# Will this change to a Trainium2 kernel pass its check?

The kernel runs 3 model parts in a row (starcoder3, gmlpb, pe) on the 8 cores of one Trainium2 chip. It is written with Tile and Bass and kept as a source tree under src/, which a build step joins into one file. The check builds it, runs it in the instruction-level simulator with the race detector on, and compares the outputs with a reference. The source before the change passes.

## The change

~~~diff
--- a/src/common/exchange.py
+++ b/src/common/exchange.py
@@ -4,6 +4,7 @@
 ALL = [list(range(8))]
 LANES = 6
 ROOT_TOTAL = 96
+LOCAL_MOST = 128
 class Exchange:
     def __init__(self, tc, pool):
         self.tc, self.pool, self.n = tc, pool, 0
@@ -42,22 +43,33 @@
     def scatter(self, name, out, in_, pattern, after=(), **sizes):
         return self._send(name, out, in_, after, sizes, rearrange=pattern)
     def to_root(self, name, out_of, in_, after=()):
+        return self._direct(name, lambda rank: [(0, out_of(rank), in_)], ROOT_TOTAL, after)
+    def to_group(self, name, parts_of, after=()):
+        near = lambda rank: [(4 * (rank // 4) + r, out, in_) for out, in_ in parts_of(rank) for r in range(4)]
+        return self._direct(name, near, None, after)
+    def _direct(self, name, sends_of, total, after):
         arrived = Count(self.tc, "x_" + name)
         i, lane = self._lane()
         self.pool.wait(*after)
-        engines = {}
+        local, arrivals = {}, [0] * 8
         for arm in self.pool.e.switch_core_id():
-            rank = arm.logical % 8
-            phys = logical_to_physical_core_id(arm.logical - rank, arm.node_id_4)
-            root, mask = CoreAddress.from_physical(phys), get_dma_mask_from_physical(arm.pa.phys, phys)
-            assert engines.setdefault(rank, mask) == mask
-            self.pool.e.remote_dma(out_of(rank), in_, arrived.sem, lane.sem, root.pnc, root.rid, mask)
-            n = 16 - mask.bit_count()
-            if n:
-                self.pool.e.nop().then_inc(lane.sem, n)
-            if rank:
-                self.pool.e.nop().then_inc(arrived.sem, ROOT_TOTAL)
-        assert sum(m.bit_count() for m in engines.values()) == ROOT_TOTAL
-        self.last[i] = self.read = lane.expect(16)
-        return arrived.expect(ROOT_TOTAL)
+            rank, base = arm.logical % 8, arm.logical - arm.logical % 8
+            engines = 0
+            for to, out, in_ in sends_of(rank):
+                phys = logical_to_physical_core_id(base + to, arm.node_id_4)
+                peer, mask = CoreAddress.from_physical(phys), get_dma_mask_from_physical(arm.pa.phys, phys)
+                self.pool.e.remote_dma(out, in_, arrived.sem, lane.sem, peer.pnc, peer.rid, mask)
+                engines += mask.bit_count()
+                if rank not in local:
+                    arrivals[to] += mask.bit_count()
+            local[rank] = engines
+            most = LOCAL_MOST if total is None else 16
+            if engines < most:
+                self.pool.e.nop().then_inc(lane.sem, most - engines)
+            if total and rank:
+                self.pool.e.nop().then_inc(arrived.sem, total)
+        total = total or arrivals[0]
+        assert all(a == total or not a for a in arrivals), arrivals
+        self.last[i] = self.read = lane.expect(most)
+        return arrived.expect(total)
 
--- a/src/common/rope.py
+++ b/src/common/rope.py
@@ -18,7 +18,7 @@
     done = pe.mark(last)
     wide.give(i, done)
     dve.wait(done)
-    mark = dve.mark(dve.e.tensor_copy(out, half(ps)[:, : tiles * 128]))
+    mark = dve.mark(dve.e.tensor_copy(out.rearrange("f (p t) -> f t p", t=tiles), half(ps)[:, : tiles * 128].rearrange("f (t p) -> f t p", t=tiles)))
     ring.give(b, mark)
     return mark
 def apply(s, rot, rot_ready, q, ready, cos, sin, tables, out, ring, temps):
--- a/src/gmlp/order.py
+++ b/src/gmlp/order.py
@@ -12,17 +12,17 @@
         enter.project(s, b, big)
         if b == 0:
             win0_over = (s.pe, s.pe.n)
-            pos.turn(s, 0, ring, s.act)
+        pos.turn(s, b, ring, s.act)
         enter.send_side(s, b)
         if b == 0:
-            plan.load_wout1(s, 0, s.m["sv"])
+            plan.load_win1(s, (2,), s.m["sv"])
         else:
-            eplan.load(s, ("w_o",), s.m["sv"])
+            eplan.load(s, ("w_q",), s.m["sv"])
         fill(s, 3)
         gate.mix(s, b, big)
         if b == 0:
-            pos.turn(s, 1, ring, s.act)
-            plan.load_wout1(s, 1, s.m["gate"])
+            plan.load_win1(s, (3,), s.m["gate"])
+            plan.load_rest1(s)
             down.pull(s, 0, 4, 1)
         fill(s, 1 if b == 0 else 2)
         out = (s.gX, s.y1)[b]
@@ -31,10 +31,11 @@
             down.own(s, 0, 4, 1)
             down.send_rows(s, 0)
             s.sp.wait(win0_over, (s.pe, s.pe.n))
-            eplan.load(s, ("w_k", "w_q", "w_v"), None)
+            eplan.load(s, ("w_k",), None)
         x = out
+    eplan.load(s, ("w_v",), s.m["gate"])
     gate.send(s, ready[0])
-    eplan.load(s, ("w_up", "w_down"), s.m["gate"])
+    eplan.load(s, ("w_o", "w_up", "w_down"), s.m["all1", 0])
     eplan.load_scales(s)
     s.m["block1_over"] = [(s.pe, s.pe.n), (s.dve, s.dve.n), (s.act, s.act.n)]
 
--- a/src/gmlp/plan.py
+++ b/src/gmlp/plan.py
@@ -36,13 +36,14 @@
     s.m["gsbs"] = []
     for b in (0, 1):
         s.m["gsbs"] += [st.load(s.gs[b], ins[N + f"g_s{b}"].partition_broadcast(128)), st.load(s.bs[b], ins[N + f"b_s{b}"].partition_broadcast(128))]
-    s.m["win", 1] = st.slices(s.win[1], rows(ins[N + "w_in1"]), 1)
-def load_wout1(s, part, after):
-    k = slice(6 * part, 6 * part + 6)
+    load_win1(s, (0, 1), None)
+def load_win1(s, ks, after):
     s.sp.wait(after)
-    s.m.setdefault(("wout", 1), []).append(s.stream.load(s.wout[1][:, k], rows(s.ins[N + "w_out1"])[:, k]))
-    if part == 0:
-        s.m["wpos", 1] = s.stream.load(s.wpos_raw, rows(s.ins[N + "w_pos1"]), s.m["pos_turned", 0])
-    else:
-        s.m["bin", 1] = _rows(s, s.rows_c, s.ins[N + "b_in1"])
+    w = rows(s.ins[N + "w_in1"])
+    for k in ks:
+        s.m.setdefault(("win", 1), []).append(s.stream.load(s.win[1][:, k : k + 1], w[:, k : k + 1]))
+def load_rest1(s):
+    s.m["bin", 1] = _rows(s, s.rows_c, s.ins[N + "b_in1"])
+    s.m["wpos", 1] = s.stream.load(s.wpos_raw, rows(s.ins[N + "w_pos1"]), s.m["pos_turned", 0])
+    s.m["wout", 1] = s.stream.slices(s.wout[1], rows(s.ins[N + "w_out1"]), 6)
 
--- a/src/main.py
+++ b/src/main.py
@@ -3,7 +3,7 @@
 _8 = ("core_a", "core_b", "hbm")
 def input_shard_spec():
     s, p = "starcoder3_", "pe_"
-    spec = {s + n: (None, _8) for n in ("w_q", "w_o", "w_up")}
+    spec = {s + n: (None, _8) for n in ("w_q", "w_k", "w_v", "w_o", "w_up")}
     spec |= {s + n: ("core_a",) for n in ("b_k", "b_v")}
     spec |= {s + n: (_8,) for n in ("b_q", "b_o", "g_m", "b_m", "b_up")}
     spec[s + "w_down"] = (_8, None)
--- a/src/pe/plan.py
+++ b/src/pe/plan.py
@@ -36,7 +36,7 @@
     s.esmall, s.eln = q.take("esmall", [128, 4, TILES], F32), q.take("eln", [128, TILES, 8], F32)
 def load_early(s, after):
     st, ins = s.stream, s.ins
-    s.m["etab"] = [st.load(r, ins[N + n].rearrange("(t p) w -> p t w", p=128), after) for n, r in zip(("cos", "sin"), s.eraw)]
+    s.m["etab"] = [st.load(r, ins[N + n].rearrange("(p t) w -> p t w", p=128), after) for n, r in zip(("cos", "sin"), s.eraw)]
     s.m["ebo"] = st.load(s.ebo, ins[N + "b_o"].unsqueeze(0))
     s.m["ebd"] = st.load(s.rows_c[96:97, :], ins[N + "b_down"].unsqueeze(0))
 def load(s, names, after):
--- a/src/schedule.py
+++ b/src/schedule.py
@@ -33,6 +33,7 @@
     vectors.place(s, g)
     s.cos, s.sin = g.take("cos", [128, 640]), g.take("sin", [128, 640])
     s.eps, s.bq_scaled = g.take("eps", [128, 1], F32), g.take("bq_scaled", [128, 3], F32)
+    s.ga, s.ba = g.take("ga", [128, 24]), g.take("ba", [128, 24])
     early = s.early = region(s, "A")
     s.wide = Ring([early.take(f"wide{i}", [128, 5, 128]) for i in range(2)])
     s.raw_tables = [early.take(n + "_raw", [128, 5, 64]) for n in ("cos", "sin")]
--- a/src/star/first.py
+++ b/src/star/first.py
@@ -7,37 +7,31 @@
     f, b, d = region(s, "F"), region(s, "B"), region(s, "D")
     s.x = Ring([f.take(f"xin{i}", [128, D]) for i in range(4)])
     s.wq = b.take("wq", [128, 24, 384])
-    s.wk, s.wv = s.early.take("wk", [128, 24, 256]), s.early.take("wv", [128, 24, 256])
+    s.wk, s.wv = s.early.take("wk", [128, 24, 32]), s.early.take("wv", [128, 24, 32])
     s.hT = (d.take("hTa", [128, 24, 384]), d.take("hTb", [128, 24, 256]))
     s.x80 = region(s, "D", 18432).take("x80", [80, D])
     s.ln_small = s.early.take("ln_small", [80, 48], F32)
     s.ln_all = s.early.take("ln_all", [128, TILES, 2], F32)
-    s.ga, s.ba = s.early.take("ga", [128, 24]), s.early.take("ba", [128, 24])
 def load_first(s):
-    x = s.ins[N + "x"]
-    count = Count(s.tc, "x80")
+    x, count = s.ins[N + "x"], Count(s.tc, "x80")
     for i in range(TILES):
         e, pid = ((s.sp, s.pid["sp"]), (s.act, s.pid["act"]))[i % 2]
         s.m["x80"] = count.add(e.e.dma_start(out=s.x80[16 * i : 16 * i + 16, :], in_=x[s.ds(pid * 16 + 128 * i, 16), :]), 16)
-    s.m["x"], s.m["wq"], s.m["wkv"] = {}, [], []
+    s.m["x"], s.m["wq"] = {}, []
     for t in range(3):
         _load_x(s, t)
+    by_partition = lambda n: s.ins[N + n].rearrange("(p k) n -> p k n", p=128)
+    s.m["wkv"] = [s.stream.load(t, by_partition(n)) for t, n in ((s.wk, "w_k"), (s.wv, "w_v"))]
 def load_rest(s):
     s.sp.wait(s.m["ln_all"])
-    _load_w(s, 0)
-    _load_w(s, 1)
-    for t in (3, 4):
-        _load_x(s, t)
-        _load_w(s, t - 1)
+    for g in range(4):
+        k = slice(6 * g, 6 * g + 6)
+        s.m["wq"] += [s.stream.load(s.wq[:, k], s.ins[N + "w_q"].rearrange("(p k) n -> p k n", p=128)[:, k])] * 6
+        if g in (1, 2):
+            _load_x(s, g + 2)
 def _load_x(s, t):
     i, slot, free = s.x.open()
     s.m["x"][t] = (i, slot, s.stream.load(slot, s.ins[N + "x"][t * 128 : (t + 1) * 128, :], free))
-def _load_w(s, g):
-    k = slice(6 * g, 6 * g + 6)
-    by_partition = lambda n: s.ins[N + n].rearrange("(p k) n -> p k n", p=128)[:, k]
-    marks = [s.stream.load(t[:, k], by_partition(n)) for t, n in ((s.wk, "w_k"), (s.wv, "w_v"))]
-    s.m["wkv"] += [marks] * 6
-    s.m["wq"] += [s.stream.load(s.wq[:, k], by_partition("w_q"))] * 6
 def stats(s):
     dve, act, sm = s.dve, s.act, s.ln_small
     dve.wait(s.m["x80"])
--- a/src/star/norm2.py
+++ b/src/star/norm2.py
@@ -4,7 +4,7 @@
 from src.common.kit import F32, ALU
 from src.common.plan import region
 from src.common.vectors import col
-from src.star.config import N, CHUNKS, TILES, D
+from src.star.config import N, TILES, D
 def place(s):
     t = region(s, "G", 2304, 2304 + 2560)
     s.norm_st = t.take("norm_st", [128, TILES, 2], F32)
@@ -12,8 +12,7 @@
     s.norm_c = [t.take(f"norm_c{i}", [128, 7], F32) for i in range(TILES)]
     s.hn = Ring([t.take(f"hn{i}", [128, 384]) for i in range(2)])
     s.hown = [s.g.take(f"hown{i}", [128, 3, 128]) for i in range(TILES)]
-    d = region(s, "D")
-    s.h2 = [d.take(f"h2_{c}", [128, 8, 3, n * 128]) for c, (_, n) in enumerate(CHUNKS)]
+    s.h2 = region(s, "D").take("h2", [128, TILES, 8, 3, 128])
 def send_stats(s, t):
     s.m["stats", t] = s.exchange.gather(f"st{t}", s.norm_got[t], s.norm_st[:, t], "R p t -> S p R t", [s.m["x2", t]])
 def normalise(s, t):
@@ -35,8 +34,6 @@
     for m in range(3):
         mark = s.dve.mark(s.dve.e.tensor_scalar(s.hown[t][:, m], half(ps)[:, m * 128 : (m + 1) * 128], col(s, N + "g_m", m), col(s, N + "b_m", m), ALU.mult, ALU.add))
     ring.give(b, mark)
-    c, (f, _) = next((i, x) for i, x in enumerate(CHUNKS) if x[0] <= t < x[0] + x[1])
-    out = s.h2[c][:, :, :, (t - f) * 128 : (t - f + 1) * 128]
-    s.m["h2", t] = s.exchange.gather(f"h{t}", out, s.hown[t], "R p h t -> S p R h t", [mark])
+    s.m["h2", t] = s.exchange.gather(f"h{t}", s.h2[:, t], s.hown[t], "R p h t -> S p R h t", [mark])
     s.m["h_read"] = [*s.m.get("h_read", []), s.exchange.read]
 
--- a/src/star/order.py
+++ b/src/star/order.py
@@ -8,10 +8,10 @@
 def front(s):
     B = s.banks.ring
     s.m["eps"] = s.dve.mark(s.dve.e.memset(s.eps, 1e-5))
+    first.load_first(s)
     _small_loads(s)
     s.act.wait(s.m["eps"])
     s.act.e.activation(s.ln_small[:, 47:48], s.eps[:80], ACT.Sqrt)
-    first.load_first(s)
     vectors.load(s)
     consts.build(s)
     s.turn_ring = B(5, 6, 7)
@@ -20,6 +20,7 @@
         s.m["tables"] = rope.table(s, raw, s.m["tables_raw"], 5, 64, True, s.wide, s.turn_ring, o)
     for t in range(3):
         first.normalise(s, t)
+    qkv.own_weights(s)
     for t in range(3):
         first.turn(s, t)
     vectors.turn(s, s.turn_ring)
@@ -28,13 +29,13 @@
     first.gain(s, 0)
     accs = [B(j).take(s.pe) for j in range(4)]
     for k in range(24):
-        if k % 6 == 0:
-            qkv.own_weights(s, k // 6)
         qkv.chunk(s, 0, k, accs)
         if k in (4, 10):
             t = 3 if k == 4 else 4
             first.normalise(s, t)
             first.turn(s, t)
+    out.load(s, s.pid["sp"])
+    up.load(s, [s.m["tables"], s.m["ln_read"], s.m["wkv_own"], (s.dve, s.m["xn", 4][1])])
     s.m["rows_gone"] = [(s.dve, s.dve.n), (s.pe, s.pe.n)]
     first.gain(s, 1, 4)
     qkv.send_kv(s, 0, *accs[3], B(3))
@@ -44,8 +45,6 @@
     accs = B(0, 1)
     s.score_ring, s.flip_ring, s.mix_ring = B(2, 3, 4), B(5, 6), B(7)
     qkv.send_kv(s, 1, *next(qkv.block(s, 1, None, accs)), accs)
-    out.load(s, s.pid["sp"])
-    up.load(s, [s.m["tables"], s.m["ln_read"], *s.m["rows_gone"], s.m["acc", 0, 2], s.m["kv", 1]])
     units = _units(s)
     for j in range(3):
         for acc in qkv.block(s, 1, j, accs):
@@ -66,7 +65,7 @@
     for t, n in ((s.ga, "g_a"), (s.ba, "b_a")):
         raw.add(s.act.e.dma_start(out=t, in_=s.ins[N + n].rearrange("(p k) -> p k", p=128)), 16)
     for t, n in zip(s.raw_tables, ("cos", "sin")):
-        s.m["tables_raw"] = raw.add(s.act.e.dma_start(out=t, in_=s.ins[N + n].rearrange("(t p) w -> p t w", p=128)), 16)
+        s.m["tables_raw"] = raw.add(s.act.e.dma_start(out=t, in_=s.ins[N + n].rearrange("(p t) w -> p t w", p=128)), 16)
 def _units(s):
     for u in range(18):
         if u < 15:
--- a/src/star/qkv.py
+++ b/src/star/qkv.py
@@ -13,25 +13,22 @@
     s.rope_a, s.rope_b = (Ring([g.take(f"rope_{n}{i}", [128, 384]) for i in range(2)]) for n in "ab")
     s.x2s = region(s, "G", at).take("x2s", [80, 8, 384])
     c = region(s, "B", 18432)
-    s.wkv_own = c.take("wkv_own", [128, 24, 4, 16])
+    s.wkv_own = c.take("wkv_own", [128, 24, 64])
     s.kv_own = [c.take(f"kv_own{p}", [128, n // 2]) for p, (_, n) in enumerate(PASSES)]
-    s.kv_all = [c.take(f"kv_all{p}", [128, 8, n // 2]) for p, (_, n) in enumerate(PASSES)]
-def own_weights(s, g):
-    k = slice(6 * g, 6 * g + 6)
-    s.dve.wait(*s.m["wkv"][6 * g])
+    s.kv_all = [c.take(f"kv_all{p}", [128, 2, 2, n // 2]) for p, (_, n) in enumerate(PASSES)]
+def own_weights(s):
+    s.dve.wait(*s.m["wkv"])
     for i, w in enumerate((s.wk, s.wv)):
-        own = w[:, k].rearrange("p k (g c) -> p k g c", g=2)[:, :, :, s.ds(s.pid["dve"] * 16, 16)]
-        mark = s.dve.mark(s.dve.e.tensor_copy(s.wkv_own[:, k, 2 * i : 2 * i + 2], own))
-    s.m["wkv_own"] = [*s.m.get("wkv_own", []), *[mark] * 6]
+        s.m["wkv_own"] = s.dve.mark(s.dve.e.tensor_copy(s.wkv_own[:, :, 32 * i : 32 * i + 32], w))
 def _kv(s, p, k, ps):
     n = PASSES[p][1] // 2
-    w = s.wkv_own[:, k].rearrange("p a c -> p (a c)")
+    w = s.wkv_own[:, k]
     for h in range(2):
         last = s.pe.e.matmul(ps[64 * h : 64 * h + 64, :n], lhsT=w, rhs=s.hT[p][:, k, h * n : (h + 1) * n], start=k == 0, stop=k == 23)
     return last
 def chunk(s, p, k, accs):
     pe = s.pe
-    pe.wait(s.m["h", p][k], s.m["wkv_own"][k], s.m["wq"][k])
+    pe.wait(s.m["h", p][k], s.m["wkv_own"], s.m["wq"][k])
     n = PASSES[p][1]
     last = _kv(s, p, k, accs[3][1])
     if k == 23:
@@ -59,18 +56,19 @@
     s.dve.wait(s.m["kv", p])
     mark = s.dve.mark(s.dve.e.tensor_copy(s.kv_own[p], ps[:, :n]))
     ring.give(i, mark)
-    s.m["kv_all", p] = s.exchange.gather(f"kv{p}", s.kv_all[p], s.kv_own[p], "R (b p) t -> S (R p) b t", [mark], p=16)
+    def parts_of(rank):
+        to = slice(32 * (rank % 4), 32 * (rank % 4) + 32)
+        return [(s.kv_all[p][to, v, h], s.kv_own[p][64 * h + 32 * v : 64 * h + 32 * v + 32, :]) for v in range(2) for h in range(2)]
+    s.m["kv_all", p] = s.exchange.to_group(f"kv{p}", parts_of, [mark])
     s.m["kv_read", p] = s.exchange.read
 def receive_kv(s, p):
     act, (t0, n) = s.act, PASSES[p]
     act.wait(s.m["kv_all", p], s.m["vec"])
-    every = s.kv_all[p].rearrange("p (h v g) t -> p h v g t", h=2, v=2)
-    group = s.ds(s.pid["act"] // 4, 1)
+    whole = s.kv_all[p].rearrange("p v h t -> p v (h t)")
     slot, k = s.rope_s.take(act)
-    cut = lambda ap: ap.rearrange("p (h t) -> p h t", h=2)
-    mark = act.mark(act.e.activation(cut(k[:, :n]), every[:, :, 0, group].squeeze(2), ACT.Identity, bias=col(s, N + "b_k"), scale=1.0))
+    mark = act.mark(act.e.activation(k[:, :n], whole[:, 0], ACT.Identity, bias=col(s, N + "b_k"), scale=1.0))
     s.m["raw_qk", p, None] = (slot, k, mark)
-    s.m["vT", p] = act.mark(act.e.activation(cut(s.vT[:, t0 : t0 + n]), every[:, :, 1, group].squeeze(2), ACT.Identity, bias=col(s, N + "b_v"), scale=1.0))
+    s.m["vT", p] = act.mark(act.e.activation(s.vT[:, t0 : t0 + n], whole[:, 1], ACT.Identity, bias=col(s, N + "b_v"), scale=1.0))
 def evacuate(s, p, j, i, ps, ring):
     n, act = PASSES[p][1], s.act
     act.wait(s.m["acc", p, j], s.m["vec"])
--- a/src/star/up.py
+++ b/src/star/up.py
@@ -16,7 +16,7 @@
     pe.wait(*(s.m["h2", t] for t in range(f, f + n)))
     for k in range(24):
         pe.wait(s.m["wu"][k])
-        last = pe.e.matmul(ps[:, :w], lhsT=s.wu[:, k, m * 128 : (m + 1) * 128], rhs=s.h2[c][:, k // 3, k % 3], start=k == 0, stop=k == 23)
+        last = pe.e.matmul(ps[:, :w], lhsT=s.wu[:, k, m * 128 : (m + 1) * 128], rhs=s.h2[:, f : f + n, k // 3, k % 3], start=k == 0, stop=k == 23)
     done = pe.mark(last)
     act.wait(done)
     s.m["hid", c] = act.mark(act.e.activation(s.hid[:, m, t0 : t0 + w], ps[:, :w], ACT.Gelu_apprx_tanh, bias=col(s, N + "b_up", m), scale=1.0))
~~~

## Review

The diff rewrites to_root in src/common/exchange.py into _direct and adds to_group, with local, arrivals and LOCAL_MOST counts. How do _lane, _send, last and read order the lanes, and which increments do the lane and arrival semaphores get?

~~~text
$ cat -n src/common/exchange.py | sed -n '1,64p'
1	from concourse.replica_groups import CoreAddress, get_dma_mask_from_physical, logical_to_physical_core_id
2	from src.common.clock import Count
3	from src.common.kit import ALU
4	ALL = [list(range(8))]
5	LANES = 6
6	ROOT_TOTAL = 96
7	class Exchange:
8	    def __init__(self, tc, pool):
9	        self.tc, self.pool, self.n = tc, pool, 0
10	        self.lanes = [Count(tc, f"sent{i}") for i in range(LANES)]
11	        self.last, self.reads = [None] * LANES, []
12	    def _lane(self):
13	        i = self.n % LANES
14	        self.n += 1
15	        self.pool.wait(self.last[i])
16	        return i, self.lanes[i]
17	    def _send(self, name, out, in_, after, sizes, **form):
18	        arrived = Count(self.tc, "x_" + name)
19	        barrier = {} if self.n else dict(bir_kernel_barrier=ALL)
20	        i, lane = self._lane()
21	        self.pool.wait(*after)
22	        self.pool.e.remote_dma_broadcast_einops(out, in_, arrived.sem, lane.sem, sizes=sizes or None, **form, **barrier)
23	        self.last[i] = self.read = lane.expect(self.pool.e.remote_dma_broadcast_local_sem_inc)
24	        return arrived.expect(16)
25	    def signal(self, name, after=()):
26	        arrived = Count(self.tc, "x_" + name)
27	        i, lane = self._lane()
28	        self.pool.wait(*after)
29	        ins = self.pool.e.remote_sem_update_broadcast(arrived.sem, lane.sem).ins
30	        self.last[i] = lane.expect(ins.local_sem_inc())
31	        return arrived.expect(ins.remote_sem_inc())
32	    def pull(self, name, out, in_, pattern, ready, **sizes):
33	        read = Count(self.tc, "x_" + name)
34	        i, lane = self._lane()
35	        self.pool.wait(ready)
36	        ins = self.pool.e.remote_dma_broadcast_einops(out, in_, read.sem, lane.sem, reduce=pattern, op=ALU.add, sizes=sizes or None).ins
37	        self.last[i] = lane.expect(self.pool.e.remote_dma_broadcast_local_sem_inc)
38	        self.reads.append(read.expect(ins.remote_sem_inc()))
39	        return self.last[i], self.reads[-1]
40	    def gather(self, name, out, in_, pattern, after=(), **sizes):
41	        return self._send(name, out, in_, after, sizes, repeat=pattern)
42	    def scatter(self, name, out, in_, pattern, after=(), **sizes):
43	        return self._send(name, out, in_, after, sizes, rearrange=pattern)
44	    def to_root(self, name, out_of, in_, after=()):
45	        arrived = Count(self.tc, "x_" + name)
46	        i, lane = self._lane()
47	        self.pool.wait(*after)
48	        engines = {}
49	        for arm in self.pool.e.switch_core_id():
50	            rank = arm.logical % 8
51	            phys = logical_to_physical_core_id(arm.logical - rank, arm.node_id_4)
52	            root, mask = CoreAddress.from_physical(phys), get_dma_mask_from_physical(arm.pa.phys, phys)
53	            assert engines.setdefault(rank, mask) == mask
54	            self.pool.e.remote_dma(out_of(rank), in_, arrived.sem, lane.sem, root.pnc, root.rid, mask)
55	            n = 16 - mask.bit_count()
56	            if n:
57	                self.pool.e.nop().then_inc(lane.sem, n)
58	            if rank:
59	                self.pool.e.nop().then_inc(arrived.sem, ROOT_TOTAL)
60	        assert sum(m.bit_count() for m in engines.values()) == ROOT_TOTAL
61	        self.last[i] = self.read = lane.expect(16)
62	        return arrived.expect(ROOT_TOTAL)
~~~

Lines 12 to 31 and 44 to 62 show that a lane waits for last[i] before reuse, and that line 19 gives bir_kernel_barrier only to a _send with n equal to 0. The kv exchange now goes through _direct, which carries no barrier. Which exchanges, waits and marks surround the kv ones?

~~~text
$ grep -rnE 'exchange\.|Exchange\(|kernel_barrier|kv_read|h_read|x2s|"wkv|rows_gone|ln_read|ln_all"' src
src/pe/mlp.py:32:        s.m["egot", j] = s.exchange.scatter(f"edn{j}", s.egot[:48, :, j * 512 : (j + 1) * 512], s.epart[:, :, j * 512 : (j + 1) * 512], "R (S p) i f -> S (i p) R f", marks)
src/pe/mlp.py:39:        dve.wait(mark, s.m["elm"], s.m["ex2s"], *s.m["down_over"])
src/pe/mlp.py:43:        marks.append(dve.mark(dve.e.tensor_tensor(s.y2[:, js], s.y2[:, js], s.ex2s.rearrange("p R f -> p (R f)")[:, js], ALU.add)))
src/pe/mlp.py:45:    s.m["all2"] = s.exchange.to_root("y2", lambda rank: out[rank], s.y2, marks)
src/pe/plan.py:12:    s.ehT, s.eh2, s.ex2s = a.take("ehT", [128, 8, T]), a.take("eh2", [128, 8, T]), a.take("ex2s", [48, 8, 128])
src/pe/attend.py:34:    s.m["emixall"] = s.exchange.gather("emix", s.emixall, s.emix, "R p t -> S p R t", [s.m["emix", h] for h in (0, 1)])
src/pe/out.py:26:    s.m["est"] = s.exchange.gather("est", s.egot_st, s.est, "R p i t -> S p R i t", [s.m["ex2", t] for t in range(TILES)])
src/pe/out.py:28:    s.m["ex2s"] = s.exchange.scatter("ex2", s.ex2s, s.ex2, "R (S p) i f -> S (i p) R f", [s.m["ex2", t] for t in range(TILES)])
src/pe/out.py:42:    s.m["eh2"] = s.exchange.gather("eh", s.eh2, s.ehown, "R p t -> S p R t", [mark])
src/schedule.py:50:    s.pool.wait(*s.exchange.last, *s.exchange.reads)
src/common/state.py:17:        self.exchange = Exchange(tc, self.pool)
src/common/exchange.py:19:        barrier = {} if self.n else dict(bir_kernel_barrier=ALL)
src/gmlp/pos.py:12:        clock.wait(done, s.m["residual_sent"], s.m["h_read"])
src/gmlp/gate.py:30:    s.m["gate"] = s.exchange.scatter(f"gate{b}", s.gate, s.mixed, "R (S p) i f -> S (i p) R f", marks)
src/gmlp/gate.py:31:    s.m["mixed_free"] = [s.exchange.read]
src/gmlp/gate.py:64:        s.m["all1", first] = s.exchange.gather(f"y1_{first}", out, in_, "R (i p) f -> S (R p) i f", [ready], p=16)
src/gmlp/enter.py:58:    s.m["sv"] = s.exchange.scatter(f"sv{b}", s.sv, v, "R (i p) (S f) -> S (R p) i f", [done], p=16)
src/gmlp/enter.py:59:    s.m["v_sent"] = s.exchange.read
src/star/down.py:21:    s.m["x2s"] = s.exchange.scatter("x2", s.x2s, s.x2, "R (S p) i f -> S (i p) R f", [s.m["x2", t] for t in range(TILES)])
src/star/down.py:22:    s.m["residual_sent"] = s.exchange.read
src/star/down.py:24:    x = s.x2s.rearrange("p R f -> p (R f)")
src/star/down.py:25:    s.dve.wait(s.m["x2s"], s.m["bd80"])
src/star/down.py:45:    s.m["ready", g, t0] = s.exchange.signal(f"rdy{g}_{t0}", [m for (_, t), m in s.m["partial", g].items() if t0 <= t < t0 + n])
src/star/down.py:48:    done, read = s.exchange.pull(f"dn{g}_{t0}", s.red[g][16 * t0 : 16 * (t0 + n)], s.part[g][:, t0 : t0 + n], "R (S p) i f -> S (i p) f", s.m["ready", g, t0])
src/star/down.py:55:    x = s.x2s.rearrange("p R f -> p (R f)")
src/star/down.py:62:    s.m["got", j] = s.exchange.scatter(f"dn{j}", s.got[:, :, at], s.part[2][:, :, at], "R (S p) i f -> S (i p) R f", [*marks, after])
src/star/down.py:65:    res = (s.c["ident"][:80, :80], s.x2s.rearrange("p R f -> p (R f)")[:, js], s.m["x2b"])
src/star/down.py:74:    s.m["all0", g] = s.exchange.to_root(f"y0_{g}", lambda rank: out[rank], s.y0[:, f * 512 : (f + w) * 512], s.m["y0", g])
src/star/first.py:14:    s.ln_all = s.early.take("ln_all", [128, TILES, 2], F32)
src/star/first.py:22:    s.m["x"], s.m["wq"], s.m["wkv"] = {}, [], []
src/star/first.py:26:    s.sp.wait(s.m["ln_all"])
src/star/first.py:39:    s.m["wkv"] += [marks] * 6
src/star/first.py:53:    s.m["ln_all"] = s.exchange.gather("ln", s.ln_all, sm[:, 36:38], "R (i p) c -> S (R p) i c", [ready], p=16)
src/star/first.py:54:    s.m["ln_read"] = s.exchange.read
src/star/first.py:57:    dve.wait(s.m["ln_all"], loaded)
src/star/norm2.py:18:    s.m["stats", t] = s.exchange.gather(f"st{t}", s.norm_got[t], s.norm_st[:, t], "R p t -> S p R t", [s.m["x2", t]])
src/star/norm2.py:40:    s.m["h2", t] = s.exchange.gather(f"h{t}", out, s.hown[t], "R p h t -> S p R h t", [mark])
src/star/norm2.py:41:    s.m["h_read"] = [*s.m.get("h_read", []), s.exchange.read]
src/star/order.py:38:    s.m["rows_gone"] = [(s.dve, s.dve.n), (s.pe, s.pe.n)]
src/star/order.py:48:    up.load(s, [s.m["tables"], s.m["ln_read"], *s.m["rows_gone"], s.m["acc", 0, 2], s.m["kv", 1]])
(51 lines in all)
~~~

The grep shows src/star/first.py line 53 as the ln gather, ahead of the kv sends if stats comes before them; that order is not yet shown. The diff moves out.load, up.load and qkv.own_weights in src/star/order.py. What is the whole program order there, and which weight loads and readers surround the moved ones?

~~~text
$ cat -n src/star/order.py | sed -n '1,80p'
1	from src.common import consts, rope, vectors
2	from src.common.clock import Count
3	from src.common.kit import ACT
4	from src.gmlp import plan as gplan
5	from src.pe import plan as eplan
6	from src.star import attend, down, first, norm2, out, qkv, up
7	from src.star.config import N
8	def front(s):
9	    B = s.banks.ring
10	    s.m["eps"] = s.dve.mark(s.dve.e.memset(s.eps, 1e-5))
11	    _small_loads(s)
12	    s.act.wait(s.m["eps"])
13	    s.act.e.activation(s.ln_small[:, 47:48], s.eps[:80], ACT.Sqrt)
14	    first.load_first(s)
15	    vectors.load(s)
16	    consts.build(s)
17	    s.turn_ring = B(5, 6, 7)
18	    first.stats(s)
19	    for raw, o in zip(s.raw_tables, (s.cos, s.sin)):
20	        s.m["tables"] = rope.table(s, raw, s.m["tables_raw"], 5, 64, True, s.wide, s.turn_ring, o)
21	    for t in range(3):
22	        first.normalise(s, t)
23	    for t in range(3):
24	        first.turn(s, t)
25	    vectors.turn(s, s.turn_ring)
26	    qkv.scale_bias(s)
27	    first.load_rest(s)
28	    first.gain(s, 0)
29	    accs = [B(j).take(s.pe) for j in range(4)]
30	    for k in range(24):
31	        if k % 6 == 0:
32	            qkv.own_weights(s, k // 6)
33	        qkv.chunk(s, 0, k, accs)
34	        if k in (4, 10):
35	            t = 3 if k == 4 else 4
36	            first.normalise(s, t)
37	            first.turn(s, t)
38	    s.m["rows_gone"] = [(s.dve, s.dve.n), (s.pe, s.pe.n)]
39	    first.gain(s, 1, 4)
40	    qkv.send_kv(s, 0, *accs[3], B(3))
41	    for j in range(3):
42	        qkv.evacuate(s, 0, j, *accs[j], B(j))
43	        qkv.rotate(s, 0, j, s.turn_ring)
44	    accs = B(0, 1)
45	    s.score_ring, s.flip_ring, s.mix_ring = B(2, 3, 4), B(5, 6), B(7)
46	    qkv.send_kv(s, 1, *next(qkv.block(s, 1, None, accs)), accs)
47	    out.load(s, s.pid["sp"])
48	    up.load(s, [s.m["tables"], s.m["ln_read"], *s.m["rows_gone"], s.m["acc", 0, 2], s.m["kv", 1]])
49	    units = _units(s)
50	    for j in range(3):
51	        for acc in qkv.block(s, 1, j, accs):
52	            if j == 0 and acc is None and "w_kv" not in s.m:
53	                s.m["w_kv"] = True
54	                qkv.receive_kv(s, 0)
55	                qkv.rotate(s, 0, None, s.flip_ring)
56	                qkv.turn_v(s, (0, 1, 2), s.flip_ring)
57	            next(units)
58	        qkv.evacuate(s, 1, j, *acc, accs)
59	        qkv.rotate(s, 1, j, s.flip_ring)
60	    qkv.receive_kv(s, 1)
61	    qkv.rotate(s, 1, None, s.flip_ring)
62	    qkv.turn_v(s, (3, 4), s.flip_ring)
63	    s.attention = units
64	def _small_loads(s):
65	    raw = Count(s.tc, "tables_raw")
66	    for t, n in ((s.ga, "g_a"), (s.ba, "b_a")):
67	        raw.add(s.act.e.dma_start(out=t, in_=s.ins[N + n].rearrange("(p k) -> p k", p=128)), 16)
68	    for t, n in zip(s.raw_tables, ("cos", "sin")):
69	        s.m["tables_raw"] = raw.add(s.act.e.dma_start(out=t, in_=s.ins[N + n].rearrange("(t p) w -> p t w", p=128)), 16)
70	def _units(s):
71	    for u in range(18):
72	        if u < 15:
73	            attend.scores(s, u, s.score_ring)
74	            attend.soften(s, u, s.score_ring)
75	        if u >= 3 and u % 3 == 2:
76	            attend.product(s, (u - 5) // 3 + 0, s.mix_ring)
77	            attend.send(s, (u - 5) // 3)
78	        if 2 <= u < 17:
79	            attend.turn(s, u - 2, s.flip_ring)
80	        yield
~~~

The diff moves ga and ba to src/schedule.py and shrinks wk and wv in the early region. Which takes lie in the regions A and G in src/schedule.py, and which come after ga and ba?

~~~text
$ cat -n src/schedule.py | sed -n '1,70p'
1	from contextlib import ExitStack
2	from src.common import consts, vectors
3	from src.common.banks import Banks
4	from src.common.clock import Ring
5	from src.common.kit import F32
6	from src.common.plan import region
7	from src.common.state import State
8	from src.gmlp import order as gmlp
9	from src.gmlp import plan as gplan
10	from src.pe import order as pe
11	from src.pe import plan as eplan
12	from src.star import attend, down, first, norm2, out, qkv, up
13	from src.star import order as star
14	def run(tc, ins, outs):
15	    with ExitStack() as stack:
16	        s = State(tc, ins, stack)
17	        s.banks = Banks(s.arena)
18	        nc = tc.nc
19	        s.pid = {n: e.partition_id() for n, e in (("sp", nc.sync), ("pool", nc.gpsimd), ("dve", nc.vector), ("act", nc.scalar))}
20	        place(s)
21	        done = {}
22	        with tc.tile_critical(name="all", done=done):
23	            star.front(s)
24	            star.back(s)
25	            gmlp.run(s)
26	            pe.run(s)
27	            finish(s, done)
28	        with tc.If(s.pid["sp"] == 0):
29	            store(tc.nc, s, outs)
30	def place(s):
31	    g = s.g = region(s, "G")
32	    consts.place(s, g)
33	    vectors.place(s, g)
34	    s.cos, s.sin = g.take("cos", [128, 640]), g.take("sin", [128, 640])
35	    s.eps, s.bq_scaled = g.take("eps", [128, 1], F32), g.take("bq_scaled", [128, 3], F32)
36	    early = s.early = region(s, "A")
37	    s.wide = Ring([early.take(f"wide{i}", [128, 5, 128]) for i in range(2)])
38	    s.raw_tables = [early.take(n + "_raw", [128, 5, 64]) for n in ("cos", "sin")]
39	    first.place(s)
40	    out.place(s)
41	    norm2.place(s)
42	    s.q_byte = g.at_ - g.first
43	    qkv.place(s)
44	    up.place(s)
45	    attend.place(s)
46	    down.place(s)
47	    gplan.place(s)
48	    eplan.place(s)
49	def finish(s, done):
50	    s.pool.wait(*s.exchange.last, *s.exchange.reads)
51	    s.pool.mark(s.pool.e.nop())
52	    shown = {"all2": s.all2, "out1": s.out1, **{("all0", g): t for g, t in enumerate(s.all0)}}
53	    for key, t in shown.items():
54	        count, n = s.m[key]
55	        done[count.sem, n] = [t[:, :]]
56	    rest = [t[:] for t in s.arena.placed]
57	    for e in (s.pe, s.act, s.dve, s.pool):
58	        done[e.sem, e.n] = []
59	    done[s.act.sem, s.act.n] = rest + [b[:] for b in s.arena.banks]
60	def store(nc, s, outs):
61	    for g, (f, n) in enumerate(down.GROUPS):
62	        nc.sync.dma_start(out=outs[0][:, f * 512 : (f + n) * 512], in_=s.all0[g][:, :])
63	        if g == 0:
64	            nc.sync.dma_start(out=outs[1], in_=s.out1[:, :])
65	    nc.sync.dma_start(out=outs[2], in_=s.all2[:, :])
~~~

The diff puts ga and ba into G after src/schedule.py line 35, behind cos and sin. src/star/order.py lines 40 and 54 send and receive kv before line 77 sends attention; kv no longer comes from all eight ranks. Which regions do the attention tiles and the moved wo and wu loads use?

~~~text
$ grep -rnE 'region\(|def region|\.take\("|FIRST|REGIONS|\.exchange, |x = s\.exchange|class Plan' src/star
src/star/down.py:7:    s.wd = region(s, "B").take("wd", [128, 6, D])
src/star/down.py:8:    e = region(s, "E")
src/star/down.py:9:    one = e.take("part1", [128, TILES, 1024])
src/star/down.py:10:    s.bd80 = region(s, "E").take("bd80", [80, D])
src/star/down.py:11:    s.part = [region(s, "E", 10240).take("part0", [128, TILES, 512]), one, e.take("part2", [128, TILES, 1536])]
src/star/down.py:13:    s.red = [region(s, "E", at).take("red0", [80, 512]), region(s, "E", at + 1024).take("red1", [80, 1024])]
src/star/down.py:14:    s.y0 = region(s, "C").take("y0", [80, D])
src/star/down.py:15:    s.got = region(s, "D").take("got", [80, 8, 1536])
src/star/first.py:7:    f, b, d = region(s, "F"), region(s, "B"), region(s, "D")
src/star/first.py:9:    s.wq = b.take("wq", [128, 24, 384])
src/star/first.py:10:    s.wk, s.wv = s.early.take("wk", [128, 24, 256]), s.early.take("wv", [128, 24, 256])
src/star/first.py:11:    s.hT = (d.take("hTa", [128, 24, 384]), d.take("hTb", [128, 24, 256]))
src/star/first.py:12:    s.x80 = region(s, "D", 18432).take("x80", [80, D])
src/star/first.py:13:    s.ln_small = s.early.take("ln_small", [80, 48], F32)
src/star/first.py:14:    s.ln_all = s.early.take("ln_all", [128, TILES, 2], F32)
src/star/first.py:15:    s.ga, s.ba = s.early.take("ga", [128, 24]), s.early.take("ba", [128, 24])
src/star/norm2.py:9:    t = region(s, "G", 2304, 2304 + 2560)
src/star/norm2.py:10:    s.norm_st = t.take("norm_st", [128, TILES, 2], F32)
src/star/norm2.py:15:    d = region(s, "D")
src/star/up.py:6:    s.wu = region(s, "A").take("wu", [128, 24, 768])
src/star/up.py:7:    q = region(s, "G", s.q_byte)
src/star/up.py:8:    s.hid = q.take("hid", [128, 6, T])
src/star/attend.py:7:    f = region(s, "F")
src/star/attend.py:11:    e = region(s, "E")
src/star/qkv.py:14:    s.x2s = region(s, "G", at).take("x2s", [80, 8, 384])
src/star/qkv.py:15:    c = region(s, "B", 18432)
src/star/qkv.py:16:    s.wkv_own = c.take("wkv_own", [128, 24, 4, 16])
src/star/out.py:6:    c, g = region(s, "C"), s.g
src/star/out.py:7:    s.wo = c.take("wo", [128, 24, 384])
src/star/out.py:9:    s.xown = g.take("xown", [128, TILES, 384])
src/star/out.py:10:    s.x2 = g.take("x2", [128, TILES, 384])
src/star/out.py:11:    tail = region(s, "F", 24 * 1024)
src/star/out.py:12:    s.bo = tail.take("bo", [1, 384])
src/star/out.py:13:    s.junk = tail.take("junk", [128, 384])
~~~

Tile wo lies in C (out.py line 7), wu in A over the early tiles (up.py line 6), and attend.py uses F and E; x in first.py line 8 lies in F. Whether the attention exchange writes peers' F was not shown. What does attend.send write, on which cores, and after which waits?

~~~text
$ cat -n src/star/attend.py | sed -n '1,65p'
1	from src.common import softmax
2	from src.common.clock import Ring
3	from src.common.plan import region
4	from src.star.config import TILES
5	UNITS = [(t, h) for t in range(TILES) for h in range(3)]
6	def place(s):
7	    f = region(s, "F")
8	    s.soft = softmax.rings(f, "sm", 512)
9	    s.pT = Ring([f.take(f"pT{i}", [128, 4, 3, 128]) for i in range(2)])
10	    s.mix = [f.take(f"mix{t}", [128, 3, 128]) for t in range(TILES)]
11	    e = region(s, "E")
12	    s.mixall = [e.take(f"mixall{t}", [128, 8, 3, 128]) for t in range(TILES)]
13	    s.m["mix_read"] = []
14	def span(t):
15	    first = 0 if t < 4 else 1
16	    return first, t + 1 - first
17	def scores(s, u, ring):
18	    t, h = UNITS[u]
19	    r0, nb = span(t)
20	    n, pe = nb * 128, s.pe
21	    b, ps = ring.take(pe)
22	    need = [s.m["qk", p, j] for p in range(1 if t < 3 else 2) for j in (None, h)]
23	    pe.wait(*need, s.m["diag"], s.m["edge"], s.m["ident"])
24	    pe.e.matmul(ps[:, :n], lhsT=s.q[:, h, t * 128 : (t + 1) * 128], rhs=s.k[:, r0 * 128 : r0 * 128 + n], start=True, stop=False)
25	    if t >= 3:
26	        pe.e.matmul(ps[:, :128], lhsT=s.c["ident"], rhs=s.c["edge"], start=False, stop=False)
27	    last = pe.e.matmul(ps[:, n - 128 : n], lhsT=s.c["ident"], rhs=s.c["diag"], start=False, stop=True)
28	    s.m["s", u] = (b, ps, n, pe.mark(last))
29	def soften(s, u, ring):
30	    b, ps, n, mark = s.m["s", u]
31	    if u == 0:
32	        for e in (s.dve, s.act):
33	            e.wait(s.m["rows_gone"])
34	    s.m["p", u] = softmax.rows(s, b, ps, n, mark, ring, s.soft, s.dve)
35	def turn(s, u, ring):
36	    t, h = UNITS[u]
37	    clock = s.dve if u % 2 and t < 3 else s.act
38	    if h == 0:
39	        s.pT_now, s.m["pT"] = s.pT.open(), []
40	    i, pT, credit = s.pT_now
41	    clock.wait(*credit)
42	    nb = span(t)[1]
43	    s.m["pT"].append(softmax.turn(s, *s.m["p", u], nb, pT[:, :nb, h], ring, clock, s.soft))
44	def product(s, t, ring):
45	    r0, nb = span(t)
46	    pe = s.pe
47	    slot, pT, _ = s.pT_now
48	    b, ps = ring.take(pe)
49	    pe.wait(*s.m["pT"], *(s.m["v", r0 + k] for k in range(nb)))
50	    for k in range(nb):
51	        last = pe.e.matmul(ps[:, :384], lhsT=s.v[:, r0 + k], rhs=pT[:, k], start=k == 0, stop=k == nb - 1)
52	    done = pe.mark(last)
53	    s.pT.give(slot, done)
54	    s.dve.wait(done)
55	    mark = s.dve.mark(s.dve.e.tensor_copy(s.mix[t], ps[:, :384].rearrange("p (h t) -> p h t", h=3)))
56	    ring.give(b, mark)
57	    s.m["mix", t] = mark
58	def send(s, t):
59	    s.m["mixall", t] = s.exchange.gather(f"mix{t}", s.mixall[t], s.mix[t], "R p h t -> S p R h t", [s.m["mix", t]])
60	    s.m["mix_read"].append(s.exchange.read)
~~~

attend.py lines 58 to 59 send mix by gather into peers' mixall in E, line 12, not F. So only E's earlier holders matter there. The new up.load guard is tables, ln_read, wkv_own and the xn 4 mark, for wu, which lies in A over the early tiles, ln_small and ln_all among them. Which engines read those early tiles in src/star/first.py, and does that guard follow them?

~~~text
$ cat -n src/star/first.py | sed -n '24,103p'
24	        _load_x(s, t)
25	def load_rest(s):
26	    s.sp.wait(s.m["ln_all"])
27	    _load_w(s, 0)
28	    _load_w(s, 1)
29	    for t in (3, 4):
30	        _load_x(s, t)
31	        _load_w(s, t - 1)
32	def _load_x(s, t):
33	    i, slot, free = s.x.open()
34	    s.m["x"][t] = (i, slot, s.stream.load(slot, s.ins[N + "x"][t * 128 : (t + 1) * 128, :], free))
35	def _load_w(s, g):
36	    k = slice(6 * g, 6 * g + 6)
37	    by_partition = lambda n: s.ins[N + n].rearrange("(p k) n -> p k n", p=128)[:, k]
38	    marks = [s.stream.load(t[:, k], by_partition(n)) for t, n in ((s.wk, "w_k"), (s.wv, "w_v"))]
39	    s.m["wkv"] += [marks] * 6
40	    s.m["wq"] += [s.stream.load(s.wq[:, k], by_partition("w_q"))] * 6
41	def stats(s):
42	    dve, act, sm = s.dve, s.act, s.ln_small
43	    dve.wait(s.m["x80"])
44	    for k in range(6):
45	        last = dve.e.bn_stats(sm[:, 6 * k : 6 * k + 6], s.x80[:, k * 512 : (k + 1) * 512])
46	    s.m["x80_read"] = dve.mark(last)
47	    dve.wait(s.m["x80_read"])
48	    mv = dve.mark(dve.e.bn_aggr(sm[:, 36:38], sm[:, 0:36].rearrange("p (a b) -> p a b", b=6)))
49	    act.wait(mv, s.m["eps"])
50	    sd = act.mark(act.e.activation(sm[:, 38:39], sm[:, 37:38], ACT.Sqrt, bias=s.eps[:80], scale=1.0))
51	    dve.wait(sd)
52	    ready = dve.mark(dve.e.reciprocal(sm[:, 37:38], sm[:, 38:39]))
53	    s.m["ln_all"] = s.exchange.gather("ln", s.ln_all, sm[:, 36:38], "R (i p) c -> S (R p) i c", [ready], p=16)
54	    s.m["ln_read"] = s.exchange.read
55	def normalise(s, t):
56	    dve, (i, x, loaded) = s.dve, s.m["x"][t]
57	    dve.wait(s.m["ln_all"], loaded)
58	    for piece in range(3):
59	        c = x[:, piece * 1024 : (piece + 1) * 1024]
60	        s.m["xn", t] = dve.mark(dve.e.tensor_scalar(c, c, s.ln_all[:, t, 0:1], s.ln_all[:, t, 1:2], ALU.subtract, ALU.mult))
61	def turn(s, t):
62	    i, x, _ = s.m["x"][t]
63	    for piece in range(3):
64	        last = _turn(s, t, piece, x.rearrange("p (q k) -> p k q", k=24), s.m["xn", t])
65	    s.x.give(i, last)
66	def _turn(s, t, piece, x, ready):
67	    b, ps = s.turn_ring.take(s.pe)
68	    s.pe.wait(ready, s.m["ident"])
69	    for k in range(8):
70	        last = s.pe.e.transpose(half(ps)[:, k * 128 : (k + 1) * 128], x[:, piece * 8 + k], s.c["ident"])
71	    done = s.pe.mark(last)
72	    p, c = (0, t) if t < 3 else (1, t - 3)
73	    out = s.hT[p][:, piece * 8 : piece * 8 + 8, c * 128 : (c + 1) * 128]
74	    clock = s.dve if piece == 2 and t < 3 else s.act
75	    clock.wait(done, s.m["x80_read"])
76	    src = half(ps).rearrange("p (k t) -> p k t", k=8)
77	    copied = clock.mark(clock.e.copy(out, src) if clock is s.act else clock.e.tensor_copy(out, src))
78	    s.turn_ring.give(b, copied)
79	    s.m["raw", p, piece, c] = copied
80	    return done
81	def gain(s, p, every=99):
82	    s.m["h", p] = []
83	    for k in range(24):
84	        e = s.dve if k % every == every - 1 else s.pool
85	        e.wait(s.m["tables_raw"], *(s.m["raw", p, k // 8, c] for c in range((3, 2)[p])))
86	        h = s.hT[p][:, k]
87	        s.m["h", p].append(e.mark(e.e.tensor_scalar(h, h, s.ga[:, k : k + 1], s.ba[:, k : k + 1], ALU.mult, ALU.add)))
~~~

Lines 43 to 60 put early-tile readers on DVE and ACT, line 53 has the exchange's gather read ln_small too, and line 51 makes DVE wait for ACT. ga and ba, now in G, shift later takes there. Which region sizes and fixed offsets bound that shift, and what do the consumers of win1, wout1 and all1 wait for?

~~~text
$ grep -rnE 'region\(s, "[ABCDEG]"[,)]|def region|[A-G]=[0-9(]|"[A-G]": |"[A-G]", |at_ >|q_byte|"wout", |"win", |"all1"|win0_over|s\.wu\[|s\.wo\[|"wkv_read|def load\(' src
src/pe/plan.py:7:    f, a, c, b = region(s, "F"), region(s, "A"), region(s, "C", 6144), region(s, "B")
src/pe/plan.py:9:    s.all1 = c.take("all1", [128, 4, 512])
src/pe/plan.py:24:    s.elm = region(s, "E", 28672).take("elm", [48, D])
src/pe/plan.py:25:    s.ebo = region(s, "F", 24 * 1024 + 1536).take("ebo", [1, 128])
src/pe/plan.py:28:    g = region(s, "G", 2304, 4864)
src/pe/plan.py:31:    q = region(s, "G", s.xown_byte, s.xown_byte + 4096)
src/pe/plan.py:32:    r = region(s, "G", s.xown_byte + 8192, s.q_byte)
src/pe/plan.py:42:def load(s, names, after):
src/pe/plan.py:50:    s.m["out1"] = s.stream.load(s.out1[:, :].rearrange("(i p) f -> p i f", p=128), s.all1, [s.m["all1", 0], s.m["all1", 3]])
src/pe/enter.py:8:    s.pool.wait(s.m["all1", 0], s.m["block1_over"])
src/pe/enter.py:12:    dve.wait(s.m["all1", 0], s.m["block1_over"])
src/schedule.py:31:    g = s.g = region(s, "G")
src/schedule.py:36:    early = s.early = region(s, "A")
src/schedule.py:42:    s.q_byte = g.at_ - g.first
src/common/stream.py:8:    def load(self, out, in_, after=()):
src/common/plan.py:4:    "G": (0, 30),
src/common/plan.py:5:    "A": (30, 66),
src/common/plan.py:6:    "B": (66, 102),
src/common/plan.py:7:    "C": (102, 120),
src/common/plan.py:8:    "D": (120, 150),
src/common/plan.py:9:    "E": (150, 180),
src/common/plan.py:10:    "F": (180, 206),
src/common/plan.py:12:def region(s, span, first=0, last=None):
src/common/vectors.py:12:def load(s):
src/build.py:158:def load(name):
src/gmlp/order.py:14:            win0_over = (s.pe, s.pe.n)
src/gmlp/order.py:33:            s.sp.wait(win0_over, (s.pe, s.pe.n))
src/gmlp/gate.py:49:    pe.wait(s.m["wout", b], s.m["bout"])
src/gmlp/gate.py:64:        s.m["all1", first] = s.exchange.gather(f"y1_{first}", out, in_, "R (i p) f -> S (R p) i f", [ready], p=16)
src/gmlp/plan.py:5:    f, c, a = region(s, "F"), region(s, "C", 6144), region(s, "A")
src/gmlp/plan.py:8:    d = region(s, "D")
src/gmlp/plan.py:10:    old = region(s, "G", s.xown_byte)
src/gmlp/plan.py:19:    s.rows_a, s.rows_c = d.take("rows_a", [128, 1024]), region(s, "D", 28672).take("rows_c", [128, 1024])
src/gmlp/plan.py:20:    s.y1 = region(s, "D", 27648).take("y1", [64, 512])
src/gmlp/plan.py:25:    s.m["win", 0] = st.slices(s.win[0], rows(ins[N + "w_in0"]), 1, after)
src/gmlp/plan.py:26:    s.m["wout", 0] = st.slices(s.wout[0], rows(ins[N + "w_out0"]), 6)
src/gmlp/plan.py:39:    s.m["win", 1] = st.slices(s.win[1], rows(ins[N + "w_in1"]), 1)
src/gmlp/plan.py:43:    s.m.setdefault(("wout", 1), []).append(s.stream.load(s.wout[1][:, k], rows(s.ins[N + "w_out1"])[:, k]))
src/gmlp/enter.py:34:        pe.wait(s.m["ghT"], s.m["win", b], s.m["bin", b])
src/star/down.py:7:    s.wd = region(s, "B").take("wd", [128, 6, D])
(62 lines in all)
~~~

src/common/plan.py lines 4 to 10 give A 36 KiB, the size of wu, and G 30 KiB; the G sum needs the qkv takes. Consumers at gate.py 49 and enter.py 34 wait on whole lists. The hunk expects 128 lane counts from mask.bit_count sums: what mask does get_dma_mask_from_physical give to same-group and other ranks?

~~~text
$ grep -rnE 'mask|0x[0-9a-fA-F]+|0b[01]+|return |if |physical' lib/concourse/replica_groups.py
(library or docs, not printed)
~~~

The grep in lib/concourse/replica_groups.py pointed at lines 576 to 581, where the HBM peer (same chip and SE, pnc ^ 1) has all 16 engines, and at lines 609 to 612, where a ring neighbour on the same chip but across the dies gets the D2D mask. How wide are those masks?

~~~text
$ grep -rnE 'def (get_dma_mask_from_physical|dma_engine_bitmask|dma_engine_.*half|crosses_d2d|logical_to_physical_core_id)|0xFFFF|same.SE|same.die|D2D mask|d2d_mask|bit_count|popcount|[Cc]ross-die' lib/concourse
(library or docs, not printed)
~~~

The hits in replica_groups.py lines 574 to 580 and 596 say that the pair peer (pnc ^ 1) uses all 16 engines and that a same-chip ring neighbour across the dies gets the D2D mask; its width was not printed. In the imported src/common/clock.py: does expect accumulate, and does a wait accept any larger value?

~~~text
$ cat -n src/common/clock.py | sed -n '1,70p'
1	class Count:
2	    def __init__(self, tc, name):
3	        self.name, self.sem, self.n = name, tc.alloc_semaphore(name), 0
4	    def add(self, ins, by=1):
5	        ins.then_inc(self.sem, by)
6	        return self.expect(by)
7	    def expect(self, by):
8	        self.n += by
9	        return (self, self.n)
10	class Clock(Count):
11	    def __init__(self, tc, engine, name):
12	        super().__init__(tc, name)
13	        self.e, self.seen = engine, {}
14	    def wait(self, *marks):
15	        for mark in marks:
16	            if mark is None:
17	                continue
18	            if isinstance(mark, list):
19	                self.wait(*mark)
20	                continue
21	            count, n = mark
22	            if self.seen.get(count.name, 0) < n:
23	                self.e.wait_ge(count.sem, n)
24	                self.seen[count.name] = n
25	    def mark(self, ins):
26	        return self.add(ins)
27	class Ring:
28	    def __init__(self, slots):
29	        self.slots, self.credit, self.n = slots, [[] for _ in slots], 0
30	    def take(self, clock):
31	        i, slot, marks = self.open()
32	        clock.wait(*marks)
33	        return i, slot
34	    def open(self):
35	        i = self.n % len(self.slots)
36	        self.n += 1
37	        marks, self.credit[i] = self.credit[i], None
38	        assert marks is not None, "the slot's last readers come later in the program"
39	        return i, self.slots[i], marks
40	    def give(self, i, *marks):
41	        self.credit[i] = [*(self.credit[i] or []), *marks]
~~~

clock.py lines 7 to 9 and 22 to 24 show cumulative expectations and wait_ge, so increments beyond 128 meet later waits early. Old n = 16 - bits and 96 over eight ranks leave one question: are near masks 16 wide and die-to-die masks 8 wide? Gmlp order and the G total stay open.

~~~text
$ grep -rnE 'bitmask_d2d|bitmask_pcie|half_bitmask|def get_dma_mask|D2D.*(engine|mask|0x)|(engine|mask).*D2D|same-SE|8 (DMA|SDMA) engines|eight engines|cross.*(engines|0x[0-9A-Fa-f]{2,4})' lib/concourse
(library or docs, not printed)
~~~

The last grep located the mask functions in lib/concourse/libnrt.py lines 533 to 538 and 702 but did not show widths, so near masks of 16 remain likely, supported by the pair rule and the sum 96. What does the check report for the changed kernel?

## Verdict

1. The change sends kv by to_group: two v times two h parts to four ranks, 16 remote_dma per core, with lane.expect(LOCAL_MOST), 128.
2. Before, exchange.py 54 to 61 padded each send by 16 - mask.bit_count(), so the lane gained exactly 16. Now padding occurs only below 128; nothing rejects a larger sum.
3. The old assertion makes eight masks to the root sum to 96. Each is at most 16, so four far ranks give at most 64 and four near ranks at least 32. Exactly 32 would need far masks of 16. replica_groups.py 574 to 580 gives the pair peer 16, so near masks are likely all 16: 4 times 4 times 16 is 256 against 128.
4. clock.py 7 to 9 and 22 to 24 accumulate expectations and use wait_ge. The kv_read wait and _lane's wait at exchange.py 15 can then be met by half of the increments, and later sends on that lane by surplus ones. This weighs most: a semaphore race.
5. Line 53 of first.py precedes kv, so the barrier remains. mixall lies in E (attend.py 12), wu in A. DVE's waits at first.py 51 and 57 order ln_small and ln_all before xn 4. pT, soft and mix wait for rows_gone.
6. Open: the G total after ga and ba, the gmlp load order and the mask widths; these weigh less.

Forecast: semaphore race.

## The check

~~~text
tile_stack_starcoder3_gmlpb_pe.py: 39 modules, 1626 lines
E   concourse.bass_interp.WorkerRaceCondition: Worker process crashed during simulation: 1 (exit code 1), 2 (exit code 1), 3 (exit code 1), 4 (exit code 1), 5 (exit code 1), 6 (exit code 1), 7 (exit code 1), 8 (exit code 1)
E   Worker 1 raised bass_rust.SemaphoreRace: Pool (I-18822) waits for semaphore $117 sent1 >= 128, which can be met by Pool (I-905) (incremented it to 16), Pool (I-906) (incremented it to 32), Pool (I-907) (incremented it to 48), Pool (I-908) (incremented it to 64), Pool (I-909) (incremented it to 80), Pool (I-910) (incremented it to 96), Pool (I-911) (incremented it to 112), Pool (I-912) (incremented it to 128) and also by Pool (I-913) (incremented it to 144), Pool (I-914) (incremented it to 160), Pool (I-915) (incremented it to 176), Pool (I-916) (incremented it to 192), Pool (I-917) (incremented it to 208), Pool (I-918) (incremented it to 224), Pool (I-919) (incremented it to 240), Pool (I-920) (incremented it to 256): on hardware the wait may pass after either.
E   (The other workers' errors are in this exception's `raised`, and on stderr.)
1 failed
~~~

## Finding the cause

The output shows Worker 1's lane sent1 gaining 16 from each of 16 remote DMAs, Pool I-905 to I-920, to 256 against a wait for 128. The other workers' messages were not shown there. Do check.log's lines for all eight workers show the same wait and increments?

~~~text
$ grep -rnE 'raised bass_rust|incremented it to 256|SemaphoreRace: ' check.log
29:bass_rust.SemaphoreRace: Pool (I-18822) waits for semaphore $117 sent1 >= 128, which can be met by Pool (I-956) (incremented it to 16), Pool (I-957) (incremented it to 32), Pool (I-958) (incremented it to 48), Pool (I-959) (incremented it to 64), Pool (I-960) (incremented it to 80), Pool (I-961) (incremented it to 9
43:bass_rust.SemaphoreRace: Pool (I-18822) waits for semaphore $117 sent1 >= 128, which can be met by Pool (I-871) (incremented it to 16), Pool (I-872) (incremented it to 32), Pool (I-873) (incremented it to 48), Pool (I-874) (incremented it to 64), Pool (I-875) (incremented it to 80), Pool (I-876) (incremented it to 9
57:bass_rust.SemaphoreRace: Pool (I-18822) waits for semaphore $117 sent1 >= 128, which can be met by Pool (I-888) (incremented it to 16), Pool (I-889) (incremented it to 32), Pool (I-890) (incremented it to 48), Pool (I-891) (incremented it to 64), Pool (I-892) (incremented it to 80), Pool (I-893) (incremented it to 9
71:bass_rust.SemaphoreRace: Pool (I-18822) waits for semaphore $117 sent1 >= 128, which can be met by Pool (I-922) (incremented it to 16), Pool (I-923) (incremented it to 32), Pool (I-924) (incremented it to 48), Pool (I-925) (incremented it to 64), Pool (I-926) (incremented it to 80), Pool (I-927) (incremented it to 9
85:bass_rust.SemaphoreRace: Pool (I-18822) waits for semaphore $117 sent1 >= 128, which can be met by Pool (I-837) (incremented it to 16), Pool (I-838) (incremented it to 32), Pool (I-839) (incremented it to 48), Pool (I-840) (incremented it to 64), Pool (I-841) (incremented it to 80), Pool (I-842) (incremented it to 9
99:bass_rust.SemaphoreRace: Pool (I-18822) waits for semaphore $117 sent1 >= 128, which can be met by Pool (I-854) (incremented it to 16), Pool (I-855) (incremented it to 32), Pool (I-856) (incremented it to 48), Pool (I-857) (incremented it to 64), Pool (I-858) (incremented it to 80), Pool (I-859) (incremented it to 9
113:bass_rust.SemaphoreRace: Pool (I-18822) waits for semaphore $117 sent1 >= 128, which can be met by Pool (I-939) (incremented it to 16), Pool (I-940) (incremented it to 32), Pool (I-941) (incremented it to 48), Pool (I-942) (incremented it to 64), Pool (I-943) (incremented it to 80), Pool (I-944) (incremented it to 
127:bass_rust.SemaphoreRace: Pool (I-18822) waits for semaphore $117 sent1 >= 128, which can be met by Pool (I-905) (incremented it to 16), Pool (I-906) (incremented it to 32), Pool (I-907) (incremented it to 48), Pool (I-908) (incremented it to 64), Pool (I-909) (incremented it to 80), Pool (I-910) (incremented it to 
142:E   Worker 1 raised bass_rust.SemaphoreRace: Pool (I-18822) waits for semaphore $117 sent1 >= 128, which can be met by Pool (I-905) (incremented it to 16), Pool (I-906) (incremented it to 32), Pool (I-907) (incremented it to 48), Pool (I-908) (incremented it to 64), Pool (I-909) (incremented it to 80), Pool (I-910)
~~~

All eight worker messages show the same wait, sent1 at 128, and increments in steps of 16; their ends are cut, but Worker 1's full list reaches 256. Their first instruction numbers are 17 apart, which likely fits 16 sends per arm. Does an expectation of 256 per lane remove the race?

The message names Pool's wait I-18822 for sent1 >= 128. On Worker 1 it can be met by I-905 to I-912 or also by I-913 to I-920, each adding 16, up to 256. In src/star/qkv.py, parts_of lists two v parts times two h parts, and to_group in src/common/exchange.py repeats each for four ranks, so _direct issues 16 remote_dma instructions on one lane: 16 times 16 is 256. The change set LOCAL_MOST to 128, and lane.expect(most) adds that number. The padding under engines < most is skipped when engines is larger, and no assertion compares them. Count.expect keeps the shortfall and Clock.wait uses wait_ge, so the lane wait can pass after eight of the 16 sends. The line LOCAL_MOST = 128 set it off.

~~~diff
--- a/src/common/exchange.py
+++ b/src/common/exchange.py
@@ -4,7 +4,7 @@
 ALL = [list(range(8))]
 LANES = 6
 ROOT_TOTAL = 96
-LOCAL_MOST = 128
+LOCAL_MOST = 256
 class Exchange:
     def __init__(self, tc, pool):
         self.tc, self.pool, self.n = tc, pool, 0
~~~

With LOCAL_MOST at 256, the lane expectation equals the 16 increments of 16 listed for Worker 1, and the seven other workers likely have the same sum. The race on sent1 should go, and the check likely passes; the G total is settled by the build, while the gmlp load order remains unread.

~~~text
tile_stack_starcoder3_gmlpb_pe.py: 39 modules, 1626 lines
Relative error of output 0 in the simulator: 5.284e-03
Relative error of output 1 in the simulator: 7.830e-03
Relative error of output 2 in the simulator: 8.526e-03
1 passed
~~~

## Why

In src/star/qkv.py, parts_of lists two v parts times two h parts, and to_group in src/common/exchange.py repeats each for four ranks, so _direct issues 16 remote_dma instructions per core on one lane. For Worker 1 the failing run lists 16 increments of 16 on sent1, up to 256, while LOCAL_MOST made lane.expect add only 128. Padding is skipped when engines exceeds most, and no assertion compares the two. The SemaphoreRace message says that Pool's wait for sent1 >= 128 can be met by I-905 to I-912 and also by I-913 to I-920. Changing only LOCAL_MOST to 256 made the check pass, which isolates that constant.

In these kernels, a lane expectation equal to the increments put on it held, 16 in to_root before the change and 256 for kv in the passing version, whereas 128 expected against 256 failed.

Read before the verdict: src/common/exchange.py:1-64, src/star/order.py:1-80, src/schedule.py:1-70, src/star/attend.py:1-65, src/star/first.py:24-103, src/common/clock.py:1-70.
